# Will this change to a Trainium2 kernel pass its check?

The kernel runs 3 model parts in a row (falcon3, mt5d, qwen306) on the 8 cores of one Trainium2 chip. It is written with Tile and Bass and kept as a source tree under src/, which a build step joins into one file. The check builds it, runs it in the instruction-level simulator with the race detector on, and compares the outputs with a reference. The source before the change passes.

## The change

~~~diff
--- a/src/falcon3/output.py
+++ b/src/falcon3/output.py
@@ -25,14 +25,19 @@
 def store(env, b):
     nc, sb = env.nc, env.sb
     yield f"y0g_{b.name}"
-    tiles = sb[f"f_y0all_{b.name}"][:].rearrange("p r (m t) -> p (r m) t", m=2)
-    out = sb[f"f_out_{b.name}"]
+    got, out = sb[f"f_y0all_{b.name}"], sb[f"f_out_{b.name}"]
+    tiles = got[:].rearrange("p r (m t) -> p (r m) t", m=2)
     for i in range(2):
         yield "bank:2"
         ps = env.ps.tile([b.n, 8, 128], BF16, 2, "nat")
-        for k in range(8):
-            transpose(env, ps[:, k, :], tiles[:, i * 8 + k, :])
-        (nc.scalar.copy if i else nc.vector.tensor_copy)(out[:, i * 1024 : (i + 1) * 1024], ps[:].rearrange("p k n -> p (k n)"))
+        engine, copy = ((nc.vector, nc.vector.tensor_copy), (nc.scalar, nc.scalar.copy))[i]
+        def fill():
+            for k in range(8):
+                last = transpose(env, ps[:, k, :], tiles[:, i * 8 + k, :])
+            return last
+        def empty():
+            return copy(out[:, i * 1024 : (i + 1) * 1024], ps[:].rearrange("p k n -> p (k n)"))
+        env.pipeline.run(engine, ps, [got, sb["ident"]], [out], fill, empty)
         yield 8 * 0.07, 2.8
     env.lend(out[:])
     nc.scalar.dma_start(out=env.outs[0][b.t0 : b.t0 + b.n, :], in_=out[:])
~~~

## Review

The change routes the output transposes and copies through env.pipeline.run with a fill and an empty function. This grep asks where pipeline is defined in src and which other callers use it.

~~~text
$ grep -rnE pipeline src
src/qwen306/cache.py:39:        env.pipeline.run(engine, ps, [kn, sb["ident"]], [kT], fill, empty)
src/common/env.py:4:from src.common.pipeline import Pipeline
src/common/env.py:13:        self.pipeline = Pipeline(self)
src/mt5d/memory.py:38:    env.pipeline.run(engine, ps, reads, [target], fill, lambda: copy(to, source))
~~~

The grep showed Pipeline imported from src.common.pipeline in line 4 of src/common/env.py and constructed in line 13. This read asks what Pipeline.run does with its engine, tile, reads, writes, fill and empty arguments.

~~~text
$ cat -n src/common/pipeline.py | sed -n '1,80p'
1	PAIRS = 4
2	class Pipeline:
3	    def __init__(self, env):
4	        self.env, self.count = env, 0
5	        self.ring = [[env.tc.alloc_semaphore(f"pipe{i}_{end}") for end in ("full", "empty")] for i in range(PAIRS)]
6	    def run(self, engine, psum, reads, writes, fill, empty):
7	        full, done = self.ring[self.count % PAIRS]
8	        self.count += 1
9	        with self.env.tc.tile_critical(done={(full, 1): list(reads), (done, 1): [psum, *writes]}):
10	            fill().then_inc(full, 1)
11	            engine.wait_ge(full, 1)
12	            empty().then_inc(done, 1)
~~~

Pipeline.run takes a pair of semaphores from a ring of PAIRS = 4, increments full after fill, and waits for full at least 1, with no clear on lines 7 to 12. Hazards: a reused pair still above zero, a missing wait on out, ps or reads. Which docs pages state what done does and how semaphores inside such a section are reset?

~~~text
$ grep -rnE 'tile_critical|done=' docs
(library or docs, not printed)
~~~

The grep pointed to docs/trainium-docs/programming-models/02-tile.md lines 118 to 160: Tile puts no waits between one instruction of a body and another, listed values are counted from the entry, and a semaphore may serve several sections. What exact ordering remains with the kernel when done is given?

~~~text
$ cat -n docs/trainium-docs/programming-models/02-tile.md | sed -n '116,172p'
(library or docs, not printed)
~~~

Those lines showed that with done Tile orders each instruction of the body behind previous work outside the body on its tensors, and raises the body's waits on a listed semaphore by what that semaphore had counted when the section began. The uncleared ring is then no fault by itself, provided that the listed values are true and no other code uses these semaphores; the order among the body's instructions stays with the kernel. What does the changed file hold, including how got arrives?

~~~text
$ cat -n src/falcon3/output.py | sed -n '1,38p'
1	from concourse import mybir
2	from src.common import exchange
3	from src.common.arena import BF16
4	from src.common.exchange import sum8
5	from src.common.pe import cost, transpose
6	ALU = mybir.AluOpType
7	def reduce(env, b, after):
8	    nc, sb = env.nc, env.sb
9	    yield f"shares_{b.name}"
10	    yield after
11	    exchange.open(env, f"y0s_{b.name}", f"f_yall_{b.name}")
12	    exchange.open(env, f"y0g_{b.name}", f"f_y0all_{b.name}")
13	    yield 0, 7.0
14	    exchange.spread(env, f"y0s_{b.name}", sb[f"f_y_{b.name}"][:].rearrange("p r f -> p (r f)"))
15	    env.weaver.signal(f"y0s_{b.name}", 6.0)
16	    yield f"y0s_{b.name}"
17	    yield "bank:2"
18	    own = sb[f"f_y0_{b.name}"]
19	    y = sum8(env, sb[f"f_yall_{b.name}"], 128, 2 * b.n, 2, "y0")
20	    x1 = sb[f"f_res{b.half}"][:]
21	    nc.vector.tensor_tensor(own[:].rearrange("p (m t) -> p m t", m=2), y[:].rearrange("p (m t) -> p m t", m=2), x1, ALU.add)
22	    exchange.gather(env, f"y0g_{b.name}", own[:])
23	    env.weaver.signal(f"y0g_{b.name}", 8.0)
24	    yield cost(8, 2 * b.n), 1.5
25	def store(env, b):
26	    nc, sb = env.nc, env.sb
27	    yield f"y0g_{b.name}"
28	    tiles = sb[f"f_y0all_{b.name}"][:].rearrange("p r (m t) -> p (r m) t", m=2)
29	    out = sb[f"f_out_{b.name}"]
30	    for i in range(2):
31	        yield "bank:2"
32	        ps = env.ps.tile([b.n, 8, 128], BF16, 2, "nat")
33	        for k in range(8):
34	            transpose(env, ps[:, k, :], tiles[:, i * 8 + k, :])
35	        (nc.scalar.copy if i else nc.vector.tensor_copy)(out[:, i * 1024 : (i + 1) * 1024], ps[:].rearrange("p k n -> p (k n)"))
36	        yield 8 * 0.07, 2.8
37	    env.lend(out[:])
38	    nc.scalar.dma_start(out=env.outs[0][b.t0 : b.t0 + b.n, :], in_=out[:])
~~~

The docs leave the ordering of the body to the kernel, with the fill increment on its last transpose. This read asks whether transpose in src/common/pe.py returns the instruction that then_inc needs, and on which engine it runs.

~~~text
$ cat -n src/common/pe.py | sed -n '1,14p'
1	from src.common.arena import F32
2	def mm_group(nc, out, pairs):
3	    pairs = list(pairs)
4	    for i, (lhsT, rhs) in enumerate(pairs):
5	        last = nc.tensor.matmul(out, lhsT=lhsT, rhs=rhs, start=i == 0, stop=i == len(pairs) - 1)
6	    return last
7	def transpose(env, out, in_, rows=128, ident="ident"):
8	    return env.nc.tensor.transpose(out, in_, env.sb[ident][0:rows, 0:rows])
9	def cost(count, n, clock=1.95):
10	    return count * max(0.031, n / clock / 1000 + 0.004)
11	def warm(env, n, bank):
12	    ps = env.ps.tile([128, 512], F32, bank, "warm")
13	    for i in range(n):
14	        env.nc.tensor.matmul(ps[:], lhsT=env.sb["warm"][:, 0:128], rhs=env.sb["warm"][:], start=i == 0, stop=i == n - 1)
~~~

transpose returns the tensor-engine instruction (pe.py line 8), so fill ends in a usable handle. Hazard: f_y0all is filled by peers, so its arrival must reach the section's PE reads. How does src/common/exchange.py receive and announce a buffer?

~~~text
$ cat -n src/common/exchange.py | sed -n '1,35p'
1	from src.common.arena import F32
2	GROUPS = [list(range(8))]
3	class Exchanges:
4	    def __init__(self, env, cc, declared):
5	        self.env, self.cc, self.declared, self.taken, self.live = env, cc, declared, 0, {}
6	    def sem(self):
7	        self.taken += 1
8	        return self.cc.sems[self.taken - 1]
9	    def open(self, name, dst):
10	        out, word = self.env.sb[dst][:], None
11	        if dst not in self.declared:
12	            word = self.sem()
13	            self.cc.shared_outs = (*self.cc.shared_outs, out)
14	            signal = self.cc.remote_sem_update_broadcast(word, release=[out])
15	            word = (word, signal.ins.remote_sem_inc())
16	        self.live[name] = (dst, word, self.sem())
17	    def send(self, name, src, how, pattern):
18	        dst, word, data = self.live.pop(name)
19	        self.env.lend(src)
20	        cc, out = self.cc, self.env.sb[dst][:]
21	        if word is not None:
22	            cc.wait_inc(*word, block_collective=True)
23	        inc = cc.remote_dma_broadcast_einops(out, src, remote_sem=data, **{how: pattern})
24	        cc.wait_inc(data, inc, acquire=[out])
25	def open(env, name, dst):
26	    env.exchanges.open(name, dst)
27	def gather(env, name, src):
28	    env.exchanges.send(name, src, "repeat", "R p f -> S p R f")
29	def spread(env, name, src):
30	    env.exchanges.send(name, src, "rearrange", "R p (S f) -> S p R f")
31	def sum8(env, recv, rows, cols, bank, name="sum"):
32	    ps = env.ps.tile([rows, cols], F32, bank, name)
33	    for r in range(8):
34	        env.nc.tensor.matmul(ps[:], lhsT=env.sb["ident"][0:rows, 0:rows], rhs=recv[:, r, :], start=r == 0, stop=r == 7)
35	    return ps
~~~

exchange.py line 24 makes wait_inc acquire the destination, and lines 12 to 15 use collective semaphores, not the ring. Hazard: got is in shared_outs. Which lib/concourse/tile.py lines rule shared_outs and acquire?

~~~text
$ grep -rnE 'shared_outs|acquire=|wait_inc' lib/concourse/tile.py
(library or docs, not printed)
~~~

The grep pointed to lib/concourse/tile.py lines 613 to 681 and 727 to 805 for the rules of acquire and wait_inc. Does acquire make later readers of the destination, such as a section's tensor-engine reads, wait?

~~~text
$ cat -n lib/concourse/tile.py | sed -n '727,806p'
(library or docs, not printed)
~~~

tile.py lines 739 to 741 state that later reads of an acquired buffer on this core wait for arrivals, which covers got. Open: one increment on the last of eight transposes must imply the seven before. Which docs lines state the completion order of tensor-engine instructions?

~~~text
$ grep -rnE 'in order|out of order|in-order|program order|completes? before' docs/trainium-docs
(library or docs, not printed)
~~~

Matmuls finish in the order of issue, with a reserve for different PE tiles (memories/02-psum.md line 210); the eight transposes of a half have one shape. Open: foreign increments or clears on the ring. Does src hold further semaphore or section uses?

~~~text
$ grep -rnE 'alloc_semaphore|sem_clear|then_inc|wait_ge|tile_critical|alloc_sbuf_tensor|alloc_psum|\.ring|no_dep|dma_reset|add_manual_dep' src
src/common/stream.py:8:        self.ring = [env.tc.alloc_semaphore(f"stream{i}") for i in range(RING)]
src/common/stream.py:9:        self.slow = [env.tc.alloc_semaphore(f"trickle{i}") for i in range(2)]
src/common/stream.py:18:        self.ring, ring = self.slow[:abreast], self.ring
src/common/stream.py:20:        self.ring = ring
src/common/stream.py:27:        sem = self.ring[self.count % len(self.ring)]
src/common/stream.py:30:        with env.tc.tile_critical(done={(sem, 16): [tile]}):
src/common/stream.py:31:            (queue or env.nc.sync).dma_start(out=tile[:], in_=source).then_inc(sem, 16)
src/common/stream.py:32:        pause = 0 if len(self.ring) > 2 else PAUSE / len(self.ring)
src/common/pipeline.py:5:        self.ring = [[env.tc.alloc_semaphore(f"pipe{i}_{end}") for end in ("full", "empty")] for i in range(PAIRS)]
src/common/pipeline.py:7:        full, done = self.ring[self.count % PAIRS]
src/common/pipeline.py:9:        with self.env.tc.tile_critical(done={(full, 1): list(reads), (done, 1): [psum, *writes]}):
src/common/pipeline.py:10:            fill().then_inc(full, 1)
src/common/pipeline.py:11:            engine.wait_ge(full, 1)
src/common/pipeline.py:12:            empty().then_inc(done, 1)
~~~

The grep answered: the ring's increments and waits stand in pipeline.py lines 10 to 12, stream.py has its own semaphores, and src has no sem_clear or dma_reset. SBUF room was not printed and stays open. What does the check of the changed kernel give?

## Verdict

1. The change puts each half of store into a done section: eight transposes, then a copy on vector or scalar. Tile's own wait between them becomes the wait for full in pipeline.py line 11; the copy increments done.
2. Inside: matmuls of one PE tile finish in the order of issue (memories/02-psum.md line 210), fill returns the last transpose (issued by pe.py line 8), and line 11 of pipeline.py waits for it before the copy. Closed.
3. Entry: got is acquired by wait_inc (exchange.py line 24; tile.py lines 739 to 741), and Tile gives body instructions the waits for earlier work on the tensors they touch (02-tile.md line 153). Closed.
4. Exit: got and ident finish at full, ps and out at done. The output DMA reads out, so it depends on done. Closed.
5. Counts: grep shows the pair incremented in pipeline.py alone, by one each per section. Tile adds the entry count and holds an increment back until the count of the section before it is reached (02-tile.md line 157). No clear exists in src. Closed.
6. Open: SBUF room was not printed. Outcome: the kernel likely passes.

Forecast: passes.

## The check

~~~text
tile_stack_falcon3_mt5d_qwen306.py: 38 modules, 1725 lines
Relative error of output 0 in the simulator: 4.362e-03
Relative error of output 1 in the simulator: 7.371e-03
Relative error of output 2 in the simulator: 7.183e-03
1 passed
~~~

## What the pass rests on

The check passed, with relative errors of 4.362e-03, 7.371e-03 and 7.183e-03, so the SBUF plan fitted as well. Line 11 of pipeline.py is only as strong as the instruction that fill returns. Does the store fail when its increment rides on the first of the eight transposes?

In a done section Tile adds no waits between body instructions, so the copy's wait for full is what orders it behind the transposes into ps. This wait covers the eight transposes because fill in src/falcon3/output.py returns the last one, and matmuls of one PE tile finish in the order of issue. If fill returns the first, full is reached after one transpose. The copy on vector or scalar can then read ps while seven transposes are still to write it, and nothing orders these accesses.

~~~diff
--- a/src/falcon3/output.py
+++ b/src/falcon3/output.py
@@ -32,9 +32,7 @@
         ps = env.ps.tile([b.n, 8, 128], BF16, 2, "nat")
         engine, copy = ((nc.vector, nc.vector.tensor_copy), (nc.scalar, nc.scalar.copy))[i]
         def fill():
-            for k in range(8):
-                last = transpose(env, ps[:, k, :], tiles[:, i * 8 + k, :])
-            return last
+            return [transpose(env, ps[:, k, :], tiles[:, i * 8 + k, :]) for k in range(8)][0]
         def empty():
             return copy(out[:, i * 1024 : (i + 1) * 1024], ps[:].rearrange("p k n -> p (k n)"))
         env.pipeline.run(engine, ps, [got, sb["ident"]], [out], fill, empty)
~~~

The build should succeed and the run should stop with a data race in PSUM bank 2 between a store transpose and the vector copy of ps; a bad read of that tile is the less likely form.

~~~text
tile_stack_falcon3_mt5d_qwen306.py: 38 modules, 1723 lines
E   concourse.bass_interp.WorkerRaceCondition: Worker process crashed during simulation: 2 (exit code 1), 3 (exit code 1), 5 (exit code 1)
E   Worker 2 raised bass_rust.PsumBankConflict: PSUM bank conflict (core 1): DVE READ(nat_96_2644) and the earlier PE WRITE(nat_96_2644) both use PSUM bank 2, partitions 0-31, and nothing orders them: the earlier instruction is PE instruction #2855 and engine DVE is only synchronized with PE instructions through #2849. Two engines may not access one 2048-byte PSUM bank within the same 32-partition quadrant at the same time, reads included and whether or not their bytes overlap (here partitions 0-127 on PE and 0-127 on DVE): the bank is one single-ported RAM per partition and the hardware does not arbitrate. On trn2 the NEFF runs to completion and NRT reports TRAINIUM_NC_ERROR_TYPE_PSUM_COLLISION (NRT_EXEC_COMPLETED_WITH_ERR, code 1004), a colliding read can return corrupted data and a colliding Activation or DVE write is mostly dropped; measured for every pairing of a PE write, an Activation read or write and a DVE read or write in one block, clean across quadrants and across banks. Order the two with a semaphore wait, or put them on different banks. (neuron-cc's scheduler fences suc
E   Prior Instruction I-2653 :  PE Matmult out=[dt.bfloat16@nat_96_2644_set+768:[[1024, 128], [1, 128]]] in=[dt.bfloat16@ident_192_set:[[128, 128], [1, 128]], dt.bfloat16@f_y0all_a_2079_set+768:[[2048, 128], [1, 128]]] start_tensor_calc=True stop_tensor_calc=True is_transpose=True tile_size=(128, 128) tile_position=(0, 0)  layer=timed_kernel
E   Current Instruction I-2656 : DVE TensorCopy wait:S[stream7]>=48 out=[dt.bfloat16@f_out_a_2522_set:[[2048, 128], [1, 1024]]] in=[dt.bfloat16@nat_96_2644_set:[[1024, 128], [1, 1024]]]  update:S[pipe2_empty]++1 layer=timed_kernel
E   Prior WRITE AP: PhysicalAccessPattern(ap=[[1024, 128], [1, 128]], offset=768, dtype=dt.bfloat16, dynamic_ap_info=None, memref='nat_96_2644', memsetref='nat_96_2644_set', shape_register=None, bass_ap=None)
E   Current READ AP: PhysicalAccessPattern(ap=[[1024, 128], [1, 1024]], offset=0, dtype=dt.bfloat16, dynamic_ap_info=None, memref='nat_96_2644', memsetref='nat_96_2644_set', shape_register=None, bass_ap=None)
E   Prior Instruction Traceback:
E     File "test_sim_stack_falcon3_mt5d_qwen306.py", line 1161, in test_tile_stack_falcon3_mt5d_qwen306
E       _rtest()
E     File "test_sim_stack_falcon3_mt5d_qwen306.py", line 867, in test_tile_stack_falcon3_mt5d_qwen306
E       _ret = tile_stack_falcon3_mt5d_qwen306_kernel(tc, ins, outs)
E     File "src/main.py:6, in tile_stack_falcon3_mt5d_qwen306_kernel
E       schedule__run(tc, ins, outs)
E     File "src/schedule.py:71, in schedule__run
E       common_env__perform(tc, ins, outs, schedule__all_bufs(), schedule__DECLARED, schedule__play)
E     File "src/common/env.py:46, in common_env__perform
E       assert env.play(cc, declared, play) == (said, sems), "the schedule differs from its rehearsal"
E     File "src/common/env.py:31, in play
E       play(self)
E     File "src/schedule.py:48, in schedule__play
E       env.weaver.run([
E     File "src/common/weave.py:63, in run
E       self.advance(live, task)
E     File "src/common/weave.py:69, in advance
E       said = next(task["gen"], None)
E     File "src/falcon3/output.py:38, in falcon3_output__store
E       env.pipeline.run(engine, ps, [got, sb["ident"]], [out], fill, empty)
E     File "src/common/pipeline.py:10, in run
E       fill().then_inc(full, 1)
E     File "src/falcon3/output.py:35, in fill
E       return [common_pe__transpose(env, ps[:, k, :], tiles[:, i * 8 + k, :]) for k in range(8)][0]
E     File "src/common/pe.py:8, in common_pe__transpose
E       return env.nc.tensor.transpose(out, in_, env.sb[ident][0:rows, 0:rows])
E   Current Instruction Traceback:
E     File "test_sim_stack_falcon3_mt5d_qwen306.py", line 1161, in test_tile_stack_falcon3_mt5d_qwen306
E       _rtest()
E     File "test_sim_stack_falcon3_mt5d_qwen306.py", line 867, in test_tile_stack_falcon3_mt5d_qwen306
E       _ret = tile_stack_falcon3_mt5d_qwen306_kernel(tc, ins, outs)
E     File "src/main.py:6, in tile_stack_falcon3_mt5d_qwen306_kernel
E       schedule__run(tc, ins, outs)
...
E       empty().then_inc(done, 1)
E     File "src/falcon3/output.py:37, in empty
E       return copy(out[:, i * 1024 : (i + 1) * 1024], ps[:].rearrange("p k n -> p (k n)"))
E   (The other workers' errors are in this exception's `raised`, and on stderr.)
1 failed
~~~

## Why

In src/falcon3/output.py, fill returns the last of eight transposes into ps; src/common/pipeline.py puts the increment of full on that instruction, and the copy's engine waits for full before the copy. The changed kernel passed. With the increment moved to the first transpose and nothing else changed, worker 2 reported a PsumBankConflict on bank 2: the DVE copy read nat_96_2644, DVE was synchronized with PE only through #2849, and nothing ordered the read with PE write #2855. The runs do not isolate the arrival of f_y0all, the reuse of semaphore pairs, or the output DMA's order behind done.

To carry away: in these runs the store held where its copy out of ps was ordered behind all eight transposes, and failed where it was ordered behind the first alone.

Read before the verdict: src/common/pipeline.py:1-80, docs/trainium-docs/programming-models/02-tile.md:116-172, src/falcon3/output.py:1-38, src/common/pe.py:1-14, src/common/exchange.py:1-35, lib/concourse/tile.py:727-806.
